# Will this change to a Trainium2 kernel pass its check?

The kernel runs 4 model parts in a row (aimv2, gmlpb, mamba370, rnnt) on the 8 cores of one Trainium2 chip. It is written with Tile and Bass and kept as a source tree under src/, which a build step joins into one file. The check builds it, runs it in the instruction-level simulator with the race detector on, and compares the outputs with a reference. The source before the change passes.

## The change

~~~diff
--- a/src/aimv2/attention.py
+++ b/src/aimv2/attention.py
@@ -105,7 +105,7 @@
         columns = vectors.turn(k, k.bank[1:3])
         lane, c = turned[2]
         lane.hold(nc.tensor, c)
-        warm(k, k.bank[3], 7)
+        warm(k, k.bank[3], 5)
         finished(k, "goff", *added[2:])
         finished(k, ["wsum", "wdiag", "prow"], (k.pe, counts[3]))
         finished(k, "wposT", *turned[2:])
--- a/src/aimv2/dense.py
+++ b/src/aimv2/dense.py
@@ -8,7 +8,7 @@
 from src.gmlpb.loads import constants
 from src.gmlpb.position import Turn, pad
 from src.mamba370 import weights
-ISSUE = {1: "down01", 2: "win1", 4: "win2", 5: "win0"}
+ISSUE = {1: "down01", 2: "win1", 4: "win2", 5: "down11"}
 def dense(k):
     nc = k.nc
     with section(k, "aimv2_dense"):
@@ -49,35 +49,31 @@
         k.dve.hold(nc.tensor, ready[-2])
         pieces = [(k.bank[0], slice(0, 384)), (k.bank[4], slice(384, 512))]
         counts = [first_sums(k, 0, bank, cols=cols, late=(gate_up.GROUPS[-1][0], ready[-1])) for bank, cols in pieces]
-        sums = gate_up.later(k, 0, (k.bank[1], k.bank[2]))
-        ready = dense_in.norm_in(k, [(lambda i=i, p=p: first_out(k, 0, *p, counts[i]), p[1]) for i, p in enumerate(pieces)], k.bank[4])
-        k.stream.issue("down10")
-        nc.scalar.preload_act_table_set(GELU)
-        left = gate_up.later_out(k, 0, (k.bank[1], k.bank[2]), sums)
         k.io[0].hold(nc.tensor, rows)
         k.io[0].hold(nc.vector, rows)
-        done = dense_in.second_half(k, ready, [k.bank[b] for b in (0, 4, 1)], left)
+        seconds = k.bank[5:8]
+        dense_in.open_second(k, seconds)
+        ready = dense_in.norm_in(k, [(lambda i=i, p=p: first_out(k, 0, *p, counts[i]), p[1]) for i, p in enumerate(pieces)], k.bank[4])
+        nc.scalar.preload_act_table_set(GELU)
+        done = dense_in.second_half(k, ready, seconds)
         nc.scalar.preload_act_table_set(LN_EXP)
         c = dense_in.norm_second(k, done)
         ready = dense_in.rstd_second(k, c)
         send = dense_in.scale_second(k, ready)
         finished(k, "gvn", (k.dve, send))
         nc.scalar.preload_act_table_set(GELU)
-        banks = [k.bank[b] for b in (3, 6, 7)]
-        k.act.hold(nc.tensor, done[0])
+        banks = [k.bank[b] for b in (3, 0, 1)]
         counts = dense_in.first_half(k, banks)
-        k.pe.hold(nc.sync, counts[-1])
-        k.stream.issue("down11")
-        k.act.hold(nc.tensor, done[2])
-        turn.tiles(k.bank[0:2], 2)
-        sums = gate_up.later(k, 1, (k.bank[2], k.bank[4]))
-        dense_in.gelu_first(k, counts, banks)
-        gelued = k.act.n
+        k.act.hold(nc.tensor, done[1])
+        turn.tiles(seconds[0:2], 2)
+        sums = gate_up.later(k, 0, (k.bank[2], k.bank[4]))
+        gelued = list(dense_in.gelu_first(k, counts, banks))
         for _ in range(2):
             turned = turn.copy(nc.vector, k.dve)
-        end = gate_up.later_out(k, 1, (k.bank[2], k.bank[4]), sums)
+        end = gate_up.later_out(k, 0, (k.bank[2], k.bank[4]), sums)
         finished(k, "wposT", turned)
-        finished(k, ["bank0", "bank1"], turned)
-        finished(k, "bank2", (k.dve, end))
-        finished(k, "bank3", (k.act, gelued))
+        for b, c in zip((3, 0, 1), gelued):
+            finished(k, f"bank{b}", (k.act, c))
+        finished(k, ["bank2", "bank4"], (k.dve, end))
+        finished(k, ["bank5", "bank6"], turned)
 
--- a/src/aimv2/gate_up.py
+++ b/src/aimv2/gate_up.py
@@ -1,10 +1,10 @@
 from src.common.dims import ABC, ACT, ALU, D, OWN
 from src.common.lanes import Ring
 AHEAD = [(0, 3), (3, 3)]
-WHOLE = [(6, 2)]
-PART = [(8, 5), (13, 5), (18, 4)]
+WHOLE = [(6, 2), (8, 2), (10, 2)]
+PART = [(12, 5), (17, 5)]
 GROUPS = AHEAD + WHOLE + PART
-LATER = [(8, 4), (12, 5), (17, 5)]
+LATER = PART
 FIRST, LAST, ALL = (0, ABC), (ABC, D), (0, OWN)
 def _weight(k, which, f):
     if f < 20:
@@ -57,8 +57,8 @@
     sg_read = {}
     for g, (f0, cnt) in enumerate(GROUPS):
         pair = banks.take(nc.tensor)
-        tokens, width = (FIRST, OWN) if g < 2 else (ALL, OWN) if g < 3 else (FIRST, ABC)
-        read = _sums(k, pair, (f0, cnt), tokens, width, g < 3)
+        tokens, width = (FIRST, OWN) if g < 2 else (ALL, OWN) if g < 5 else (FIRST, ABC)
+        read = _sums(k, pair, (f0, cnt), tokens, width, g < 5)
         sg = k[f"sg{g % 2}"][:].rearrange("p i t -> p (i t)")[:, 0:width * cnt].rearrange("p (i t) -> p i t", t=width)
         view = [p[:, 0:width * cnt].rearrange("p (i t) -> p i t", t=width) for p in pair]
         k.pe.hold(nc.scalar, read[0])
--- a/src/aimv2/project.py
+++ b/src/aimv2/project.py
@@ -39,8 +39,9 @@
         view, c = flip(k, bank, k["h2_1"][:], 128, 4)
         k.pe.hold(nc.vector, c)
         gain = column(k, "aimv2_g_m", 8)
-        for t in range(8):
-            last = nc.vector.tensor_scalar(k["h2T"][:, t, ABC:ABC + D], view[:, t % 4, D * (t // 4):D * (t // 4) + D], gain[:, t:t + 1], None, ALU.mult)
+        for n in range(2):
+            tiles = slice(4 * n, 4 * n + 4)
+            last = nc.vector.tensor_tensor(k["h2T"][:, tiles, ABC:ABC + D], view[:, :, D * n:D * n + D], gain[:, tiles].unsqueeze(2).to_broadcast([128, 4, D]), ALU.mult)
         return k.dve, k.dve(last)
     def root(self):
         k, nc, dve, st = self.k, self.k.nc, self.k.dve, self.k["stats2"]
@@ -58,9 +59,11 @@
             k.dve.hold(nc.tensor, self.scaled[n])
             view, c = flip(k, banks[n], k["h2_0"][:, 512 * n:512 * n + 512], ABC, 4)
             k.pe.hold(engine, c)
-            for t in range(4):
-                to, g = k["h2T"][:, 4 * n + t, 0:ABC], gain[:, 4 * n + t:4 * n + t + 1]
-                last = engine.activation(to, view[:, t], ACT.Copy, scale=g) if engine is nc.scalar else engine.tensor_scalar(to, view[:, t], g, None, ALU.mult)
+            if engine is nc.vector:
+                last = engine.tensor_tensor(k["h2T"][:, 4:8, 0:ABC], view, gain[:, 4:8].unsqueeze(2).to_broadcast([128, 4, ABC]), ALU.mult)
+            else:
+                for t in range(4):
+                    last = engine.activation(k["h2T"][:, t, 0:ABC], view[:, t], ACT.Copy, scale=gain[:, t:t + 1])
             out.append((lane, lane(last)))
         return out
 
--- a/src/gmlpb/dense_in.py
+++ b/src/gmlpb/dense_in.py
@@ -19,20 +19,20 @@
     dve.hold(nc.tensor, c)
     view, c = flip(k, bank, xn[:], ABC, 4)
     return flip_out(k, k["ghT"][:], view, c, column(k, "gmlpb_g_a0", 8))
-def second_half(k, ready, banks, free):
+def open_second(k, banks):
+    for j in range(3):
+        k.nc.tensor.matmul(banks[j][0:ABC, :], k["ones"][32:33, 0:ABC], k["brow"][32:33, 512 * j:512 * j + 512], start=True, stop=False)
+def second_half(k, ready, banks):
     nc, pe, act = k.nc, k.pe, k.act
     done = []
     for j in range(3):
         ps = banks[j]
         (name, c0, n), = _weight(k, HALF + 512 * j, 512)
         k.stream.ready(nc.tensor, name)
-        if j == 2:
-            k.dve.hold(nc.tensor, free)
         for kt in range(4):
             k.dve.hold(nc.tensor, ready - 3 + kt)
-            nc.tensor.matmul(ps[0:ABC, :], k["ghT"][:, kt, :], k[name][:, kt, c0:c0 + n], start=kt == 0, stop=False)
-        c = pe(nc.tensor.matmul(ps[0:ABC, :], k["ones"][32:33, 0:ABC], k["brow"][32:33, 512 * j:512 * j + 512], start=False, stop=True))
-        pe.hold(nc.scalar, c)
+            last = nc.tensor.matmul(ps[0:ABC, :], k["ghT"][:, kt, :], k[name][:, kt, c0:c0 + n], start=False, stop=kt == 3)
+        pe.hold(nc.scalar, pe(last))
         done.append(act(nc.scalar.activation(k["gv"][:, 512 * j:512 * j + 512], ps[0:ABC, :], ACT.Gelu_apprx_tanh)))
     return done
 def norm_second(k, done):
@@ -65,5 +65,5 @@
         k.pe.hold(k.nc.scalar, counts[g])
         for i in range(cnt):
             last = k.nc.scalar.activation(k["uT"][:, u0 + i, :], banks[g][:, ABC * i:ABC * i + ABC], ACT.Gelu_apprx_tanh, bias=k["ucols"][:, u0 + i:u0 + i + 1])
-        k.act(last)
+        yield k.act(last)
 
--- a/src/gmlpb/dense_out.py
+++ b/src/gmlpb/dense_out.py
@@ -1,9 +1,10 @@
 from src.aimv2 import gate_up
-from src.aimv2.down import first_out, release, rest_out, rest_sums
+from src.aimv2.down import first_out, release
 from src.common.dims import ABC, ALU, LN_EXP
-from src.common.pe import Feed, warm
+from src.common.pe import warm
 from src.common.section import behind, finished, section
 from src.mamba370.own import norm_in, turned
+from src.rnnt import drive, loop
 def dense_out(k):
     nc, pe, dve = k.nc, k.pe, k.dve
     with section(k, "gmlpb_out"):
@@ -26,14 +27,14 @@
             for t in range(4 * g, 4 * g + 4):
                 mm = nc.tensor.matmul(k.bank[5][0:ABC, :], prod[:, t, :], k[f"wout{t // 6}"][:, t % 6, :], start=False, stop=t == 11)
         c = pe(mm)
-        multiplied = gate_up.later_mul(k, 2, k.bank[0:2])
+        multiplied = gate_up.later_mul(k, 1, (k.bank[3], k.bank[0]))
         finished(k, "hid", (dve, multiplied))
         for h in range(2):
             k.stream.release(f"wout{h}", pe, c)
         pe.hold(nc.vector, c)
         added = dve(nc.vector.tensor_tensor(y[:], k.bank[5][0:ABC, :], k["y0_0"][:, 0:512], ALU.add))
         finished(k, "y1", (dve, added))
-        k.first.take(8)
+        k.first.take(9)
         sent = norm_in(k, added, k.bank[6])
         finished(k, "send4", (dve, sent))
         dve.hold(nc.tensor, multiplied)
@@ -41,15 +42,13 @@
         finished(k, "y1T", (k.act, copied))
         k.first.drain()
         summed = pe.n
-        rest = Feed(rest_sums(k, k.bank[0], 0, 8))
-        rest.drain()
         first_out(k, 1, k.bank[7], count=summed)
-        summed = pe.n
+        state = loop.first(k, k.bank[3])
+        drive.bias_columns(k)
         release(k, 0)
         last = warm(k, k.bank[4], 1, 64)
         k.pool(nc.gpsimd.memset(k["pre"][:, :, 0:4], 0.0))
-        rest_out(k, k.bank[0], summed, "x1_1")
-        finished(k, ["bank0", "bank1", "bank5", "bank6", "bank7"], (pe, summed), (dve, dve.n), (k.act, copied))
+        finished(k, ["bank0", "bank1", "bank3", "bank5", "bank6", "bank7"], (pe, summed), (dve, dve.n), (k.act, copied))
         finished(k, "bank4", (pe, last))
         behind(k)
 
--- a/src/gmlpb/spatial.py
+++ b/src/gmlpb/spatial.py
@@ -5,6 +5,7 @@
 from src.common.section import behind, finished, section
 from src.gmlpb.config import parts
 from src.mamba370.weights import tap_diagonals
+BANKS = (3, 0, 1, 2)
 def spatial(k):
     nc, pe = k.nc, k.pe
     with section(k, "gmlpb_spatial"):
@@ -12,7 +13,7 @@
         copied, started = [], False
         for q in range(2):
             for th in range(2):
-                ps = k.bank[2 * q + th]
+                ps = k.bank[BANKS[2 * q + th]]
                 for c in range(8):
                     for rows, cols in parts(q):
                         mm = nc.tensor.matmul(ps[rows, 0:384], recv[:, c, cols], wposT[:, c, 384 * th:384 * th + 384], start=c == 0, stop=c == 7)
@@ -25,15 +26,16 @@
                 copied.append((k.dve, k.dve(nc.vector.scalar_tensor_tensor(k[f"send3_{q}"][:, 4 * th:4 * th + 4, :], out, k["ucols"][:, 12 + q:13 + q], off, ALU.mult, ALU.add))))
         for q in range(2):
             finished(k, f"send3_{q}", copied[2 * q + 1])
-        for b in range(2, 4):
-            finished(k, f"bank{b}", copied[b])
+        for i in range(2, 4):
+            finished(k, f"bank{BANKS[i]}", copied[i])
         behind(k)
         k.dve.hold(nc.vector)
         tap_diagonals(k)
         k.dve.hold(nc.tensor, copied[1][1])
-        sums = gate_up.later(k, 2, k.bank[0:2])
-        gate_up.later_tanh(k, 2, k.bank[0], sums[0])
+        pair = (k.bank[3], k.bank[0])
+        sums = gate_up.later(k, 1, pair)
+        gate_up.later_tanh(k, 1, pair[0], sums[0])
         k.first = Feed(first_pieces(k, 1, k.bank[7]))
-        k.first.take(4)
+        k.first.take(3)
         finished(k, "bank7", (pe, sums[1]))
 
--- a/src/mamba370/partial.py
+++ b/src/mamba370/partial.py
@@ -14,13 +14,12 @@
         for f in range(2):
             last = g.tensor_scalar(k["mwos"][:, f], k["mwos"][:, f], column(k, "own_g_o", 2)[:, f:f + 1], None, ALU.mult)
         self.s.mark("wo", k.pool, last)
-    def product(self, t):
+    def product(self, t, f):
         k, s, nc = self.k, self.s, self.k.nc
         number, reader = BANKS[t]
         s.need(nc.tensor, "wo", reader)
-        for f in range(2):
-            s.need(nc.tensor, f"F{f}")
-            last = nc.tensor.matmul(k.bank[number][:], k["mwos"][:, f, 128 * t:128 * t + 128], k[f"send5_{f}"][:].rearrange("p c l -> p (c l)"), start=f == 0, stop=f == 1)
+        s.need(nc.tensor, f"F{f}")
+        last = nc.tensor.matmul(k.bank[number][:], k["mwos"][:, f, 128 * t:128 * t + 128], k[f"send5_{f}"][:].rearrange("p c l -> p (c l)"), start=f == 0, stop=f == 1)
         s.mark(f"Y{t}", k.pe, last)
     def out(self, t, engine, lane):
         k, s = self.k, self.s
--- a/src/mamba370/sequence.py
+++ b/src/mamba370/sequence.py
@@ -1,6 +1,5 @@
 from src.common.dims import LN_EXP
 from src.common.lanes import Steps
-from src.common.pe import warm
 from src.common.section import behind, finished, section
 from src.mamba370 import link, steps
 from src.mamba370.mix import Mix
@@ -87,12 +86,12 @@
         mix.finish(0)
         nc.scalar.preload_act_table_set(LN_EXP)
         mix.join(3)
-        s.need(nc.tensor, "behind")
-        warm(k, bank[0], 4)
+        for t in range(4):
+            part.product(t, 0)
         mix.product(3)
         mix.finish(1)
         for t in range(4):
-            part.product(t)
+            part.product(t, 1)
             part.out(t, *(act if t % 2 else dve))
         for b, name in ((1, "Uz1"), (4, "F1"), (5, "X2"), (6, "X3")):
             finished(k, f"bank{b}", s.at[name])
--- a/src/rnnt/drive.py
+++ b/src/rnnt/drive.py
@@ -4,8 +4,7 @@
 GATES = (("r", 0, 4), ("n", 2, 5), ("z", 1, 6))
 def sums(k, bank):
     return k.bank[bank][:, 0:4 * A].rearrange("p (t a) -> p t a", t=4)
-def biases(k, ready):
-    k.dve.hold(k.nc.tensor, ready)
+def biases(k):
     for _, gate, bank in GATES:
         mm(k, sums(k, bank), k["ident"][:], k["rbias"][:, 4 * gate:4 * gate + 4].unsqueeze(2).to_broadcast([128, 4, A]), True)
 def bias_columns(k):
--- a/src/rnnt/last.py
+++ b/src/rnnt/last.py
@@ -5,14 +5,12 @@
 from src.mamba370 import own
 from src.rnnt import drive, loop, mlp
 LOADS = {0: "rup0", 2: "rup1", 4: "rdn0", 6: "rdn1"}
+REST = (2, 1, 1, 1, 1, 1, 1, 2, 0, 1)
 def last(k):
     nc = k.nc
     with section(k, "last"):
-        nc.scalar.preload_act_table_set(LN_EXP)
-        drive.bias_columns(k)
-        state = loop.first(k, k.bank[5])
-        drive.biases(k, state)
-        first_n = loop.early(k, state)
+        drive.biases(k)
+        first_n = loop.early(k)
         padded = k.pool(nc.gpsimd.memset(k["trC"][:], 0.0))
         gained = own.gained(k)
         product = Feed(own.w_out(k, gained, k.bank[2]))
@@ -23,7 +21,7 @@
         ready = own.add(k, scale, k.bank[2], k.pe.n, "y2T0")
         driven = drive.drive(k, ready)
         k.pool.hold(nc.vector, padded)
-        at, rest = {}, Feed(rest_sums(k, k.bank[0], 8, 22))
+        at, rest = {}, Feed(rest_sums(k, k.bank[0], 0, 22))
         def between(i):
             if i in LOADS:
                 k.pe.hold(nc.sync)
@@ -32,11 +30,10 @@
                 at["rows"] = own.rows(k, at.get("second", ready), k.bank[2], f"y2T{i // 4}")
             if i in (1, 2):
                 at["sums"] = own.add_up(k, i - 1, k.bank[3])
-            if i:
-                rest.take(1)
-            if i == 7:
+            rest.take(REST[i])
+            if i == 9:
                 at["rest"] = k.pe.n
-                release(k, 1, 2)
+                release(k, 0, 1, 2)
             if i == 8:
                 mlp.early(k, k.dve.n)
             if i == 9:
@@ -46,7 +43,7 @@
                 own.rows_out(k, at["rows"], k.bank[2], i // 4)
             if i == 2:
                 at["second"] = own.add(k, scale, k.bank[3], at["sums"], "y2T1")
-            if i == 7:
+            if i == 9:
                 rest_out(k, k.bank[0], at["rest"], "y0_1")
         end = loop.loop(k, driven, first_n, between, after)
         nc.scalar.preload_act_table_set(LN_EXP)
--- a/src/rnnt/loop.py
+++ b/src/rnnt/loop.py
@@ -21,8 +21,7 @@
     k.pe.hold(nc.vector, c)
     dve(nc.vector.tensor_copy(k["h0T"][:], view))
     return dve(nc.vector.tensor_copy(k["state0"][:], view))
-def early(k, ready):
-    k.dve.hold(k.nc.tensor, ready)
+def early(k):
     k.stream.ready(k.nc.tensor, "rback0", "rback1")
     return {bank: _back(k, bank, gate, k["h0T"], 0) for bank, gate in BACK}[N]
 def loop(k, driven, first_n, between, after):
--- a/src/rnnt/plan.py
+++ b/src/rnnt/plan.py
@@ -3,9 +3,9 @@
 from src.common.dims import BF16, F32, SEQ
 from src.rnnt.config import DIM
 PLAN = {
-    "rbias": (W + 44160, [128, 12], BF16),
-    "h0T": (W + 44192, [128, 4, SEQ], BF16),
-    **{n: (W + 44256 + 96 * i, [128, 4, SEQ], F32) for i, n in enumerate(("state0", "state1", "rg", "zg", "ng", "rn", "rn2", "gap", "part"))},
+    "rbias": (W + 46464, [128, 12], BF16),
+    "h0T": (W + 46496, [128, 4, SEQ], BF16),
+    **{n: (W + 46560 + 96 * i, [128, 4, SEQ], F32) for i, n in enumerate(("state0", "state1", "rg", "zg", "ng", "rn", "rn2", "gap", "part"))},
     "trC": (W + 53536, [128, 4, 64], BF16),
     "bmd": (CONST + 1664, [128, DIM], BF16),
     "x3": (W + 54048, [128, 4, 64], F32),
~~~

## Review

The change moves banks, weights order, the rbias/h0T/state addresses and loop.first. Which files make up the source tree, and what are they called?

~~~text
$ wc -l src/*
     1 src/NAME
    78 src/aimv2/attend.py
   118 src/aimv2/attention.py
     8 src/aimv2/config.py
    82 src/aimv2/dense.py
    40 src/aimv2/down.py
    73 src/aimv2/gate_up.py
    28 src/aimv2/loads.py
    44 src/aimv2/norm.py
    46 src/aimv2/plan.py
    65 src/aimv2/project.py
    43 src/aimv2/qkv.py
    40 src/aimv2/scores.py
   206 src/build.py
    19 src/common/arena.py
    40 src/common/consts.py
    10 src/common/dims.py
    22 src/common/exchange.py
    36 src/common/kit.py
    42 src/common/lanes.py
    15 src/common/norms.py
    38 src/common/outputs.py
    40 src/common/pe.py
    31 src/common/section.py
    44 src/common/stream.py
    67 src/common/vectors.py
     7 src/gmlpb/config.py
    68 src/gmlpb/dense_in.py
    54 src/gmlpb/dense_out.py
    30 src/gmlpb/loads.py
    29 src/gmlpb/offset.py
    26 src/gmlpb/plan.py
    30 src/gmlpb/position.py
    38 src/gmlpb/spatial.py
    26 src/main.py
     4 src/mamba370/config.py
    33 src/mamba370/link.py
    14 src/mamba370/loads.py
    52 src/mamba370/mix.py
    70 src/mamba370/own.py
    29 src/mamba370/partial.py
    52 src/mamba370/plan.py
    48 src/mamba370/project.py
   109 src/mamba370/sequence.py
    56 src/mamba370/steps.py
    26 src/mamba370/weights.py
     3 src/rnnt/config.py
    26 src/rnnt/drive.py
    55 src/rnnt/last.py
    12 src/rnnt/loads.py
    61 src/rnnt/loop.py
   100 src/rnnt/mlp.py
    22 src/rnnt/plan.py
    44 src/schedule.py
  2400 total
~~~

The listing gave 54 or so files, with dense.py at 82 lines. What does the dense section do on each engine in the order before the change, and which waits stand ahead of the banks?

~~~text
$ cat -n src/aimv2/dense.py | sed -n '1,80p'
1	from src.aimv2 import gate_up
2	from src.aimv2.down import first_out, first_sums
3	from src.aimv2.project import Own
4	from src.common import vectors
5	from src.common.dims import ACT, GELU, LN_EXP, SILU
6	from src.common.section import finished, section
7	from src.gmlpb import dense_in
8	from src.gmlpb.loads import constants
9	from src.gmlpb.position import Turn, pad
10	from src.mamba370 import weights
11	ISSUE = {1: "down01", 2: "win1", 4: "win2", 5: "win0"}
12	def dense(k):
13	    nc = k.nc
14	    with section(k, "aimv2_dense"):
15	        own, turn = Own(k), Turn(k)
16	        k.stream.issue("wout0")
17	        rows = constants(k, k.io[0])
18	        own.last_sums()
19	        own.sums(0)
20	        own.last_root()
21	        c = own.sums(1)
22	        k.pe.hold(nc.sync, c)
23	        k.stream.issue("wpg")
24	        ready = [own.last_turn(k.bank[6])]
25	        own.root()
26	        turn.tiles(k.bank[4:6], 0)
27	        for lane, c in ready:
28	            lane.hold(nc.tensor, c)
29	        gate_up.ahead(k, 0, (k.bank[0], k.bank[1]))
30	        ready += own.turn((k.bank[7], k.bank[6]))
31	        gate_up.ahead(k, 1, (k.bank[2], k.bank[3]))
32	        k.stream.take(nc.vector)
33	        nc.scalar.preload_act_table_set(SILU)
34	        for _ in range(2):
35	            copied = turn.copy(nc.scalar, k.act)
36	        def behind(g):
37	            if g == 0:
38	                pad(k, nc.vector, k.dve, "wposT")
39	            if g in ISSUE:
40	                k.stream.issue(ISSUE[g])
41	            if g == 1:
42	                weights.halves(k)
43	            if 2 <= g <= 4:
44	                weights.fold(k, g - 2)
45	        ready = gate_up.gate_up(k, ready, behind)
46	        nc.scalar.preload_act_table_set(LN_EXP)
47	        k.act(nc.scalar.activation(k["hf"][:], k["spread"][:, vectors.A_LOG], ACT.Exp))
48	        copied[0].hold(nc.tensor, copied[1])
49	        k.dve.hold(nc.tensor, ready[-2])
50	        pieces = [(k.bank[0], slice(0, 384)), (k.bank[4], slice(384, 512))]
51	        counts = [first_sums(k, 0, bank, cols=cols, late=(gate_up.GROUPS[-1][0], ready[-1])) for bank, cols in pieces]
52	        sums = gate_up.later(k, 0, (k.bank[1], k.bank[2]))
53	        ready = dense_in.norm_in(k, [(lambda i=i, p=p: first_out(k, 0, *p, counts[i]), p[1]) for i, p in enumerate(pieces)], k.bank[4])
54	        k.stream.issue("down10")
55	        nc.scalar.preload_act_table_set(GELU)
56	        left = gate_up.later_out(k, 0, (k.bank[1], k.bank[2]), sums)
57	        k.io[0].hold(nc.tensor, rows)
58	        k.io[0].hold(nc.vector, rows)
59	        done = dense_in.second_half(k, ready, [k.bank[b] for b in (0, 4, 1)], left)
60	        nc.scalar.preload_act_table_set(LN_EXP)
61	        c = dense_in.norm_second(k, done)
62	        ready = dense_in.rstd_second(k, c)
63	        send = dense_in.scale_second(k, ready)
64	        finished(k, "gvn", (k.dve, send))
65	        nc.scalar.preload_act_table_set(GELU)
66	        banks = [k.bank[b] for b in (3, 6, 7)]
67	        k.act.hold(nc.tensor, done[0])
68	        counts = dense_in.first_half(k, banks)
69	        k.pe.hold(nc.sync, counts[-1])
70	        k.stream.issue("down11")
71	        k.act.hold(nc.tensor, done[2])
72	        turn.tiles(k.bank[0:2], 2)
73	        sums = gate_up.later(k, 1, (k.bank[2], k.bank[4]))
74	        dense_in.gelu_first(k, counts, banks)
75	        gelued = k.act.n
76	        for _ in range(2):
77	            turned = turn.copy(nc.vector, k.dve)
78	        end = gate_up.later_out(k, 1, (k.bank[2], k.bank[4]), sums)
79	        finished(k, "wposT", turned)
80	        finished(k, ["bank0", "bank1"], turned)
~~~

The listing put gate_up.py at 73 lines. How do _sums, later, later_out, later_mul and the sg tiles depend on GROUPS and LATER, and what sizes do they assume?

~~~text
$ cat -n src/aimv2/gate_up.py | sed -n '1,73p'
1	from src.common.dims import ABC, ACT, ALU, D, OWN
2	from src.common.lanes import Ring
3	AHEAD = [(0, 3), (3, 3)]
4	WHOLE = [(6, 2)]
5	PART = [(8, 5), (13, 5), (18, 4)]
6	GROUPS = AHEAD + WHOLE + PART
7	LATER = [(8, 4), (12, 5), (17, 5)]
8	FIRST, LAST, ALL = (0, ABC), (ABC, D), (0, OWN)
9	def _weight(k, which, f):
10	    if f < 20:
11	        name = f"{('gate', 'up')[which]}{f // 4}"
12	        return name, k[name][:, :, 128 * (f % 4):128 * (f % 4) + 128]
13	    return "gu5", k["gu5"][:, which, :, 128 * (f - 20):128 * (f - 20) + 128]
14	def _sums(k, pair, tiles, tokens, width, free=True):
15	    (f0, cnt), (t0, n) = tiles, tokens
16	    for f in range(f0, f0 + cnt):
17	        counts = []
18	        for which in range(2):
19	            name, w = _weight(k, which, f)
20	            k.stream.ready(k.nc.tensor, name)
21	            at = width * (f - f0) + (t0 if width == OWN else 0)
22	            for kt in range(8):
23	                last = k.nc.tensor.matmul(pair[which][:, at:at + n], w[:, kt, :], k["h2T"][:, kt, t0:t0 + n], start=kt == 0, stop=kt == 7)
24	            if f == f0 + cnt - 1 or f % 4 == 3:
25	                counts.append(k.pe(last))
26	        if free and (f % 4 == 3 or f == 21):
27	            for m in ("gate", "up") if f < 20 else ():
28	                k.stream.release(f"{m}{f // 4}", k.pe, k.pe.n)
29	            if f == 21:
30	                k.stream.release("gu5", k.pe, k.pe.n)
31	    return counts
32	def ahead(k, g, pair):
33	    _sums(k, pair, AHEAD[g], LAST, OWN, False)
34	def later(k, g, pair):
35	    return _sums(k, pair, LATER[g], LAST, D)
36	def _tokens(g, bank):
37	    return bank[:, 0:D * LATER[g][1]].rearrange("p (i t) -> p i t", t=D)
38	def later_tanh(k, g, bank, count):
39	    k.pe.hold(k.nc.scalar, count)
40	    k.dve.hold(k.nc.scalar)
41	    return k.act(k.nc.scalar.activation(k["dth"][:, 0:LATER[g][1]], _tokens(g, bank), ACT.Tanh, scale=0.5))
42	def later_mul(k, g, pair, count=0):
43	    nc, (f0, cnt) = k.nc, LATER[g]
44	    part = k["dpart"][:, 0:cnt]
45	    k.dve(nc.vector.scalar_tensor_tensor(part, k["dth"][:, 0:cnt], 1.0, _tokens(g, pair[0]), ALU.add, ALU.mult))
46	    k.pe.hold(nc.vector, count)
47	    k.dve.hold(nc.vector)
48	    return k.dve(nc.vector.scalar_tensor_tensor(k["hid"][:, f0:f0 + cnt, ABC:OWN], part, 0.5, _tokens(g, pair[1]), ALU.mult, ALU.mult))
49	def later_out(k, g, pair, counts):
50	    k.act.hold(k.nc.vector, later_tanh(k, g, pair[0], counts[0]))
51	    return later_mul(k, g, pair, counts[1])
52	def gate_up(k, ready, behind):
53	    nc, act, dve, hid = k.nc, k.act, k.dve, k["hid"]
54	    banks = Ring([(k.bank[2 * i], k.bank[2 * i + 1]) for i in range(2)])
55	    for lane, c in ready:
56	        lane.hold(nc.tensor, c)
57	    sg_read = {}
58	    for g, (f0, cnt) in enumerate(GROUPS):
59	        pair = banks.take(nc.tensor)
60	        tokens, width = (FIRST, OWN) if g < 2 else (ALL, OWN) if g < 3 else (FIRST, ABC)
61	        read = _sums(k, pair, (f0, cnt), tokens, width, g < 3)
62	        sg = k[f"sg{g % 2}"][:].rearrange("p i t -> p (i t)")[:, 0:width * cnt].rearrange("p (i t) -> p i t", t=width)
63	        view = [p[:, 0:width * cnt].rearrange("p (i t) -> p i t", t=width) for p in pair]
64	        k.pe.hold(nc.scalar, read[0])
65	        if g >= 2:
66	            dve.hold(nc.scalar, sg_read[g - 2])
67	        c = act(nc.scalar.activation(sg, view[0], ACT.Silu))
68	        act.hold(nc.vector, c)
69	        k.pe.hold(nc.vector, read[1])
70	        sg_read[g] = dve(nc.vector.tensor_tensor(hid[:, f0:f0 + cnt, 0:width], sg, view[1], ALU.mult))
71	        banks.give((act, c), (dve, sg_read[g]))
72	        behind(g)
73	    return [sg_read[g] for g in range(len(GROUPS))]
~~~

The listing put src/common/stream.py at 44 lines. In which order are streamed weights issued, and what does issue, ready and release wait for?

~~~text
$ cat -n src/common/stream.py | sed -n '1,44p'
1	from src.common.arena import RING, SLOT, SLOTS
2	from src.common.lanes import Lane
3	from src.common.section import finished
4	class Stream:
5	    def __init__(self, k, loads, slots):
6	        self.k, self.loads, self.next = k, loads, 0
7	        self.lane = [Lane(k.tc, f"slot{s}") for s in range(SLOTS + 1)]
8	        self.slot = {load[0]: s for load, s in zip(loads, slots, strict=True)}
9	        self.holder, self.freed = {}, set()
10	        self.credit, self.arrival = {}, {}
11	        k.lanes += self.lane
12	        k.loose |= set(self.lane)
13	    def restart(self):
14	        self.credit, self.arrival = {}, {}
15	    def take(self, engine):
16	        name, shape, _ = self.loads[self.next]
17	        s = self.slot[name]
18	        old = self.holder.get(s)
19	        assert old is None or old in self.freed, f"{name} would overwrite {old}, which is still in use"
20	        for lane, count in self.credit.pop(s, ()):
21	            lane.hold(engine, count)
22	        self.holder[s] = name
23	        self.next += 1
24	        return self.k.place(name, RING + SLOT * s, shape)
25	    def issue(self, upto):
26	        k = self.k
27	        while upto not in self.holder.values() or self.holder[self.slot[upto]] != upto:
28	            name, _, parts = self.loads[self.next]
29	            t, lane = self.take(k.nc.sync), self.lane[self.slot[name]]
30	            for where, src in parts(k):
31	                lane.dma(k.nc.sync.dma_start(out=t[where], in_=src))
32	            self.arrival[name] = lane.n
33	            finished(k, name, (lane, lane.n))
34	    def ready(self, engine, *names):
35	        for name in names:
36	            if name in self.arrival:
37	                self.lane[self.slot[name]].hold(engine, self.arrival[name])
38	    def release(self, name, lane, count, last=True):
39	        s = self.slot[name]
40	        arrived = [(self.lane[s], self.arrival[name])] if name in self.arrival else []
41	        finished(self.k, name, *arrived, (lane, count))
42	        if last:
43	            self.credit[s] = ((lane, count),)
44	            self.freed.add(name)
~~~

The listing put src/schedule.py at 44 lines. Does it hold tables of stream slots, lifetimes of tiles or the order of the sections that the change leaves untouched?

~~~text
$ cat -n src/schedule.py | sed -n '1,44p'
1	from src.aimv2 import loads as aimv2_loads
2	from src.aimv2.attention import attention
3	from src.aimv2.dense import dense
4	from src.common import exchange, outputs
5	from src.common.dims import ABC
6	from src.gmlpb import loads as gmlpb_loads
7	from src.gmlpb.dense_out import dense_out
8	from src.gmlpb.spatial import spatial
9	from src.mamba370 import loads as mamba_loads
10	from src.mamba370.sequence import sequence
11	from src.rnnt.last import last
12	from src.rnnt import loads as rnnt_loads
13	LOADS = [*gmlpb_loads.POSITION, *aimv2_loads.FIRST, mamba_loads.W_IN[0], gmlpb_loads.W_OUT[0], *mamba_loads.W_IN[1:], *aimv2_loads.DOWN[0],
14	         *gmlpb_loads.W_IN, *aimv2_loads.DOWN[1][:2], gmlpb_loads.W_OUT[1], aimv2_loads.DOWN[1][2], mamba_loads.W_OUT[2], *mamba_loads.W_OUT[:2], *rnnt_loads.GATES[2:],
15	         *rnnt_loads.GATES[:2], *rnnt_loads.DENSE]
16	SLOT = [*range(14), 1,
17	        0, 14, 2, 3,
18	        4, 5, 6,
19	        7, 0, 2,
20	        8, 9,
21	        10, 11,
22	        0, 13, 12,
23	        2, 7, 1, 14,
24	        10, 3, 4, 8, 0]
25	def run(k):
26	    attention(k)
27	    turn = "R e S t -> S e R t"
28	    exchange.send(k, (k["recv1a"][:], k["send1a"][:], turn), (k["recv1b"][:], k["send1b"][:], turn))
29	    dense(k)
30	    exchange.send(k, (k["recv2"][0:ABC], k["gvn"][:].rearrange("p (s f) -> p s f", s=8), "R t S f -> S t R f"))
31	    spatial(k)
32	    exchange.send(k, *[(k[f"recv3_{q}"][:], k[f"send3_{q}"][:], "R f S t -> S f R t") for q in range(2)])
33	    dense_out(k)
34	    exchange.send(k, (k["recv4"][:], k["send4"][:], "R p q l -> S p R q l"))
35	    arrived = k.nc.gpsimd.tensor_copy(k["ghalf"][0:1, 0:1], k["recv4"][0:1, 0, 0, 0:1])
36	    early = outputs.gather_early(k, arrived)
37	    sequence(k)
38	    exchange.send(k, *[(k[f"recv5_{f}"][:], k[f"send5_{f}"][:], "R p S l -> S p R l") for f in range(2)])
39	    arrived = k.nc.gpsimd.tensor_copy(k["ghalf"][0:1, 1:2], k["recv5_1"][0:1, 0, 0:1])
40	    with k.tc.issue_after(arrived.ins):
41	        exchange.send(k, *[(k[f"recvb_{i}"][:], k[f"sendb_{i}"][:], "R p S q l -> S p R q l") for i in range(2)])
42	    outputs.store_early(k, *early)
43	    last(k)
44	    outputs.late(k, arrived)
~~~

lanes.py stands at 42 lines in the listing. How do hold, Ring and Steps count and skip waits?

~~~text
$ cat -n src/common/lanes.py | sed -n '1,42p'
1	class Lane:
2	    def __init__(self, tc, name):
3	        self.sem, self.n, self.seen = tc.alloc_semaphore(name), 0, {}
4	    def restart(self):
5	        self.n, self.seen = 0, {}
6	    def __call__(self, inst, by=1):
7	        inst.then_inc(self.sem, by)
8	        self.n += by
9	        return self.n
10	    def dma(self, inst):
11	        return self(inst, 16)
12	    def hold(self, engine, count=None):
13	        count = self.n if count is None else count
14	        if count > self.seen.get(engine.engine, 0):
15	            engine.wait_ge(self.sem, count)
16	            self.seen[engine.engine] = count
17	class Ring:
18	    def __init__(self, items):
19	        self.items, self.turn = list(items), -1
20	        self.credit = [None] * len(self.items)
21	    def take(self, *engines):
22	        self.turn += 1
23	        credit = self.credit[self.turn % len(self.items)]
24	        for lane, count in credit or ():
25	            for engine in engines:
26	                lane.hold(engine, count)
27	        return self.items[self.turn % len(self.items)]
28	    def give(self, *credit):
29	        self.credit[self.turn % len(self.items)] = credit
30	class Steps:
31	    def __init__(self, k):
32	        self.k, self.at, self.reader = k, {}, {}
33	    def need(self, engine, *names):
34	        for name in names:
35	            lane, count = self.at[name]
36	            lane.hold(engine, count)
37	    def mark(self, name, lane, inst):
38	        self.at[name] = (lane, lane(inst))
39	    def take(self, engine, buffer, reader):
40	        if buffer in self.reader:
41	            self.need(engine, self.reader[buffer])
42	        self.reader[buffer] = reader
~~~

The change replaces Feed(rest_sums(k, bank, 0, 8)) and (8, 22) by (0, 22) with REST. What do first_pieces, first_out, first_sums, rest_sums, rest_out and release in down.py yield?

~~~text
$ cat -n src/aimv2/down.py | sed -n '1,40p'
1	from src.common.dims import ABC, ALU, D
2	from src.common.pe import Feed
3	from src.common.section import finished
4	TILES = 22
5	def first_pieces(k, n, bank, lo=0, hi=TILES, cols=slice(0, 512), late=(TILES, 0)):
6	    nc = k.nc
7	    for f in range(lo, hi):
8	        if f == late[0]:
9	            k.dve.hold(nc.tensor, late[1])
10	        k.stream.ready(nc.tensor, f"down{n}{f // 8}")
11	        last = nc.tensor.matmul(bank[0:ABC, cols], k["hid"][:, f, 0:ABC], k[f"down{n}{f // 8}"][:, f % 8, cols], start=f == lo, stop=f == hi - 1)
12	        if f == hi - 1:
13	            k.pe(last)
14	        yield
15	def first_sums(k, *args, **kwargs):
16	    Feed(first_pieces(k, *args, **kwargs)).drain()
17	    return k.pe.n
18	def first_out(k, n, bank, cols=slice(0, 512), count=None):
19	    k.pe.hold(k.nc.vector, count)
20	    place = slice(512 * n + cols.start, 512 * n + cols.stop)
21	    c = k.dve(k.nc.vector.tensor_tensor(k["y0_0"][:, place], bank[0:ABC, cols], k["x1_0"][:, place], ALU.add))
22	    finished(k, "y0_0", (k.dve, c))
23	    return c
24	def rest_sums(k, bank, lo, hi):
25	    nc = k.nc
26	    for f in range(lo, hi):
27	        for n in range(2):
28	            k.stream.ready(nc.tensor, f"down{n}{f // 8}")
29	            last = nc.tensor.matmul(bank[D * n:D * n + D, :], k["hid"][:, f, ABC:ABC + D], k[f"down{n}{f // 8}"][:, f % 8, :], start=f == lo, stop=f == hi - 1)
30	        if f == hi - 1:
31	            k.pe(last)
32	        if f % 2:
33	            yield
34	def release(k, *pieces):
35	    for j in pieces:
36	        for n in range(2):
37	            k.stream.release(f"down{n}{j}", k.pe, k.pe.n)
38	def rest_out(k, bank, count, name):
39	    k.pe.hold(k.nc.vector, count)
40	    finished(k, name, (k.dve, k.dve(k.nc.vector.tensor_tensor(k[name][:], bank[:], k["x1_1"][:], ALU.add))))
~~~

The change gives the loop in last.py the REST schedule. What is the present order in last.py?

~~~text
$ cat -n src/rnnt/last.py | sed -n '1,55p'
1	from src.aimv2.down import release, rest_out, rest_sums
2	from src.common.dims import LN_EXP, SIGMOID
3	from src.common.pe import Feed, warm
4	from src.common.section import behind, finished, section
5	from src.mamba370 import own
6	from src.rnnt import drive, loop, mlp
7	LOADS = {0: "rup0", 2: "rup1", 4: "rdn0", 6: "rdn1"}
8	def last(k):
9	    nc = k.nc
10	    with section(k, "last"):
11	        nc.scalar.preload_act_table_set(LN_EXP)
12	        drive.bias_columns(k)
13	        state = loop.first(k, k.bank[5])
14	        drive.biases(k, state)
15	        first_n = loop.early(k, state)
16	        padded = k.pool(nc.gpsimd.memset(k["trC"][:], 0.0))
17	        gained = own.gained(k)
18	        product = Feed(own.w_out(k, gained, k.bank[2]))
19	        product.take()
20	        scale = own.scale(k, gained, k.bank[3])
21	        product.drain()
22	        nc.scalar.preload_act_table_set(SIGMOID)
23	        ready = own.add(k, scale, k.bank[2], k.pe.n, "y2T0")
24	        driven = drive.drive(k, ready)
25	        k.pool.hold(nc.vector, padded)
26	        at, rest = {}, Feed(rest_sums(k, k.bank[0], 8, 22))
27	        def between(i):
28	            if i in LOADS:
29	                k.pe.hold(nc.sync)
30	                k.stream.issue(LOADS[i])
31	            if i in (0, 4):
32	                at["rows"] = own.rows(k, at.get("second", ready), k.bank[2], f"y2T{i // 4}")
33	            if i in (1, 2):
34	                at["sums"] = own.add_up(k, i - 1, k.bank[3])
35	            if i:
36	                rest.take(1)
37	            if i == 7:
38	                at["rest"] = k.pe.n
39	                release(k, 1, 2)
40	            if i == 8:
41	                mlp.early(k, k.dve.n)
42	            if i == 9:
43	                warm(k, k.bank[2], 2)
44	        def after(i):
45	            if i in (0, 4):
46	                own.rows_out(k, at["rows"], k.bank[2], i // 4)
47	            if i == 2:
48	                at["second"] = own.add(k, scale, k.bank[3], at["sums"], "y2T1")
49	            if i == 7:
50	                rest_out(k, k.bank[0], at["rest"], "y0_1")
51	        end = loop.loop(k, driven, first_n, between, after)
52	        nc.scalar.preload_act_table_set(LN_EXP)
53	        end = mlp.mlp(k, end)
54	        finished(k, "y3", (k.dve, end))
55	        behind(k)
~~~

Hazards open: (a) seven groups put group 6 on banks 0 and 1 (gate_up.py line 54), while dense.py line 49 holds PE for ready[-2] alone before bank 0 is rewritten; (b) slots 8 and 9 at the earlier issue; (c) rbias, h0T and state addresses; (d) counts of Feed; (e) bank 3 live across spatial and dense_out; (f) the lost DVE holds in biases and early. For (c): where do the tiles of the mamba370 part lie relative to W + 46464 up to W + 47424, the end of part after nine tiles of 96 bytes from W + 46560?

~~~text
$ cat -n src/mamba370/plan.py | sed -n '1,52p'
1	from src.common.arena import CONST, EXTRA, RECV
2	from src.common.arena import WORK as W
3	from src.common.dims import AB, BF16, CORES, F32
4	from src.mamba370.config import DIM, T
5	PLAN = {
6	    "dtap": (W + 41856, [128, 16, 128], BF16),
7	    "dskip": (W + 45952, [128, 2, 128], BF16),
8	    "hn": (W + 16896, [AB, 512], BF16),
9	    "mjunk": (W + 17920, [AB, 512], BF16),
10	    "send4": (W + 18944, [128, 4, AB], BF16),
11	    "mstats": (W + 64896, [128, 8], F32),
12	    "recv4": (RECV + 8704, [128, CORES, 4, AB], BF16),
13	    "mhT": (W + 20448, [128, 4, T], BF16),
14	    "pre": (W + 24544, [128, 4, 516], BF16),
15	    "u": (W + 28672, [128, 4, T], BF16),
16	    "zs": (W + 9728, [128, 2, T], BF16),
17	    **{n: (CONST + 2688 + 64 * i, [128, 4, 4], F32) for i, n in enumerate(("xb", "ab", "da", "runp"))},
18	    "parts": (CONST + 3744, [128, 4, 12], BF16),
19	    "runt": (CONST + 3840, [128, 4, 4], F32),
20	    "run3": (W + 47872, [12, T], BF16),
21	    "runc": (W + 51968, [128, 4, 4], F32),
22	    "dtc": (W + 52032, [128, 4, 4], F32),
23	    "vd": (W + 52096, [128, 4, 4, 64], BF16),
24	    "gt": (W + 54144, [128, 1280], BF16),
25	    "fd0": (W + 56704, [128, 1280], BF16),
26	    "fd1": (W + 16896, [128, 1280], BF16),
27	    "lt0": (W + 59264, [128, 1280], BF16),
28	    "lt1": (W + 61824, [128, 1280], BF16),
29	    "dg0": (W + 6144, [128, 4, 128], F32),
30	    "dg1": (W + 49920, [128, 4, 128], F32),
31	    "th0": (W, [128, T], BF16),
32	    "th1": (W + 1024, [128, T], BF16),
33	    "th2": (W + 2048, [128, T], BF16),
34	    "th3": (W + 3072, [128, T], BF16),
35	    "send5_0": (EXTRA + 6144, [128, CORES, AB], BF16),
36	    "send5_1": (EXTRA + 7168, [128, CORES, AB], BF16),
37	    "recv5_0": (RECV + 12800, [128, CORES, AB], BF16),
38	    "recv5_1": (RECV + 13824, [128, CORES, AB], BF16),
39	    "sendb_0": (W, [128, CORES, 2, AB], BF16),
40	    "sendb_1": (W + 2048, [128, CORES, 2, AB], BF16),
41	    "recvb_0": (RECV, [128, CORES, 2, AB], BF16),
42	    "recvb_1": (RECV + 2048, [128, CORES, 2, AB], BF16),
43	    "gfull": (W + 20480, [128, 2, CORES, AB], BF16),
44	    "mg": (W + 24576, [128, 2, CORES, AB], BF16),
45	    "sq": (W + 26624, [128, 2, CORES, AB], BF16),
46	    "y2": (W + 22528, [AB, DIM], BF16),
47	    "y1T": (W + 19712, [128, 4, AB], BF16),
48	    "mrs": (W + 6144, [128, AB], F32),
49	    "mpart": (W + 6400, [128, 4, AB], F32),
50	    "y2T0": (W + 7424, [128, 4, AB], BF16),
51	    "y2T1": (W + 8192, [128, 4, AB], BF16),
52	}
~~~

(c) dskip is placed at W + 45952 and run3 at W + 47872, around the new tiles. For (d) and (f): which loads do GATES and DENSE of rnnt name, and where are the h0 and rbias tiles read?

~~~text
$ grep -rnE 'rup|rdn|GATES|DENSE|"h0"|"rbias"|def take|def drain|\"h0T\"|def bias_columns' src
src/aimv2/norm.py:39:    def drain(self, i):
src/aimv2/attention.py:116:        finished(k, ["brows", "blhs", "spread", "h0"], (vector_lane, rows), (k.act, spread), (k.pe, counts[3]))
src/aimv2/scores.py:7:    def take(self, name, reader):
src/schedule.py:14:         *gmlpb_loads.W_IN, *aimv2_loads.DOWN[1][:2], gmlpb_loads.W_OUT[1], aimv2_loads.DOWN[1][2], mamba_loads.W_OUT[2], *mamba_loads.W_OUT[:2], *rnnt_loads.GATES[2:],
src/schedule.py:15:         *rnnt_loads.GATES[:2], *rnnt_loads.DENSE]
src/common/stream.py:15:    def take(self, engine):
src/common/lanes.py:21:    def take(self, *engines):
src/common/lanes.py:39:    def take(self, engine, buffer, reader):
src/common/vectors.py:19:    "h0": (CONST + 1664, [SEQ, 512], BF16),
src/common/vectors.py:55:    lane.dma(start(out=k["h0"][:], in_=ins["rnnt_h0"]))
src/common/pe.py:23:    def take(self, n=1):
src/common/pe.py:34:    def drain(self):
src/rnnt/drive.py:4:GATES = (("r", 0, 4), ("n", 2, 5), ("z", 1, 6))
src/rnnt/drive.py:9:    for _, gate, bank in GATES:
src/rnnt/drive.py:10:        mm(k, sums(k, bank), k["ident"][:], k["rbias"][:, 4 * gate:4 * gate + 4].unsqueeze(2).to_broadcast([128, 4, A]), True)
src/rnnt/drive.py:11:def bias_columns(k):
src/rnnt/drive.py:12:    return k.dve(k.nc.vector.tensor_copy(k["rbias"][:], column(k, "rnnt_b_in", 12)))
src/rnnt/drive.py:18:    for name, gate, bank in GATES:
src/rnnt/last.py:7:LOADS = {0: "rup0", 2: "rup1", 4: "rdn0", 6: "rdn1"}
src/rnnt/loop.py:20:    view, c = flip(k, bank, k["h0"][:], SEQ, 4)
src/rnnt/loop.py:22:    dve(nc.vector.tensor_copy(k["h0T"][:], view))
src/rnnt/loop.py:27:    return {bank: _back(k, bank, gate, k["h0T"], 0) for bank, gate in BACK}[N]
src/rnnt/mlp.py:61:    k.stream.ready(nc.tensor, "rup0", "rup1", "rdn0", "rdn1")
src/rnnt/mlp.py:69:                last = nc.tensor.matmul(bank[:, 64 * i:64 * i + 64], k[f"rup{f // 8}"][:, kt, 128 * (f % 8):128 * (f % 8) + 128], k["rhT"][:, kt], start=kt == 0, stop=kt == 3)
src/rnnt/mlp.py:92:            last = _rows(k, j, slice(0, 256), k["rhid"][:, f, :], k[f"rdn{f // 8}"][:, f % 8, 256 * j:256 * j + 256], False, f == 15)
src/rnnt/mlp.py:94:    for name in ("rwo", "rup0", "rup1", "rdn0", "rdn1"):
src/rnnt/plan.py:6:    "rbias": (W + 44160, [128, 12], BF16),
src/rnnt/plan.py:7:    "h0T": (W + 44192, [128, 4, SEQ], BF16),
src/rnnt/loads.py:6:GATES = [(f"rin{h}", [128, 2, 3, 512], _gates("rnnt_w_in", h)) for h in range(2)]
src/rnnt/loads.py:7:GATES += [(f"rback{h}", [128, 2, 3, 512], _gates("rnnt_w_back", h)) for h in range(2)]
src/rnnt/loads.py:8:DENSE = [("rwo", [128, 4, 512], _plain("rnnt_w_o", 0, 512, 0, 512))]
src/rnnt/loads.py:9:DENSE += [(f"rup{h}", [128, 4, 1024], _plain("rnnt_w_mup", 1024 * h, 1024, 0, 512)) for h in range(2)]
src/rnnt/loads.py:10:DENSE += [(f"rdn{h}", [128, 8, 512], _plain("rnnt_w_mdown", 0, 512, 1024 * h, 1024 * h + 1024)) for h in range(2)]
~~~

For (a): position.py is where Turn.copy and Turn.tiles live, as dense.py line 9 imports them. Is there any later ACT count that PE waits for before first_sums?

~~~text
$ cat -n src/gmlpb/position.py | sed -n '1,30p'
1	from src.common.dims import A, AB, ABC, BF16
2	def pad(k, engine, lane, name):
3	    return lane(engine.memset(k[name][ABC:128], 0.0))
4	def permute(k, tiles):
5	    g = k.nc.gpsimd
6	    for t in tiles:
7	        name = f"wp{t // 4}"
8	        k.stream.ready(g, name)
9	        src, out = k[name][:, t % 4, :], k[f"wpp{t}"]
10	        g.tensor_copy(out[:, :, 0:A].rearrange("p c (i j) -> p c i j", i=10), src[:, 0:480].rearrange("p (i c j) -> p c i j", i=10, c=8))
11	        g.tensor_copy(out[:, :, A:AB], src[:, 480:512].rearrange("p (c r) -> p c r", c=8))
12	        c = k.pool(g.tensor_copy(out[:, :, AB:ABC], src[:, 512:768].rearrange("p (c r) -> p c r", c=8)))
13	        if t % 4 == 3:
14	            k.stream.release(name, k.pool, c)
15	class Turn:
16	    def __init__(self, k):
17	        self.k, self.open = k, []
18	    def tiles(self, banks, first):
19	        k = self.k
20	        for t, bank in enumerate(banks, first):
21	            ps = bank[:].bitcast(BF16)[0:ABC, 0:768].rearrange("p (c t) -> p c t", c=8)
22	            for c in range(8):
23	                last = k.nc.tensor.transpose(ps[:, c], k[f"wpp{t}"][:, c, :], k["ident"][0:ABC, 0:ABC])
24	            self.open.append((t, ps, k.pe(last)))
25	    def copy(self, engine, lane):
26	        k = self.k
27	        t, ps, count = self.open.pop(0)
28	        k.pe.hold(engine, count)
29	        copy = engine.copy if engine is k.nc.scalar else engine.tensor_copy
30	        return lane, lane(copy(k["wposT"][0:ABC, :, ABC * t:ABC * t + ABC], ps))
~~~

For (d): pe.py defines Feed, flip, flip_out and mm. How many pieces does take advance?

~~~text
$ cat -n src/common/pe.py | sed -n '1,40p'
1	from src.common.dims import ALU, BF16
2	def mm(k, out, lhsT, rhs, start, stop=False):
3	    return k.nc.tensor.matmul(out, lhsT, rhs, start=start, stop=stop, skip_group_check=True)
4	def flip(k, bank, src, n, tiles, width=128):
5	    step = 1024 // tiles
6	    ps = bank[:].bitcast(BF16).rearrange("p (t n) -> p t n", n=step)
7	    for t in range(tiles):
8	        last = k.nc.tensor.transpose(ps[0:width, t, 0:n], src[:, width * t:width * t + width], k["ident"][0:n, 0:n])
9	    return ps[0:width, :, 0:n], k.pe(last)
10	def flip_out(k, out, view, count, cols=None):
11	    k.pe.hold(k.nc.vector, count)
12	    if cols is None:
13	        return k.dve(k.nc.vector.tensor_copy(out, view))
14	    tiles = view.shape[1]
15	    for t in range(tiles):
16	        c = k.dve(k.nc.vector.tensor_scalar(out[:, t, :], view[:, t, :], cols[:, t:t + 1], cols[:, tiles + t:tiles + t + 1], ALU.mult, ALU.add))
17	    return c
18	class Feed:
19	    def __init__(self, *pieces):
20	        self.queue = list(pieces)
21	    def add(self, *pieces):
22	        self.queue += pieces
23	    def take(self, n=1):
24	        for i in range(n):
25	            while self.queue:
26	                try:
27	                    next(self.queue[0])
28	                    break
29	                except StopIteration:
30	                    self.queue.pop(0)
31	            else:
32	                return i
33	        return n
34	    def drain(self):
35	        while self.take():
36	            pass
37	def warm(k, bank, n, columns=512):
38	    for _ in range(n):
39	        last = k.nc.tensor.matmul(bank[:, 0:columns], k["ones"][:], k["ones"][:, 0:1].to_broadcast([128, columns]), start=True, stop=True)
40	    return k.pe(last)
~~~

New hazard (g): rnnt loads line 9 and SLOT put rup1 in slot 4 of down00, issued at step 2 before f 6 and 7. Each piece of rest_sums covers two f, so REST[0] = 2 and REST[1] = 1 at steps 0 and 1 cover f 0 to 5. Does the run report the reuse of bank 0, or the reuse of slot 4?

## Verdict

1. GROUPS grows from six entries to seven. The Ring in gate_up.py line 54 alternates banks 0/1 and 2/3, so the last group moves from banks 2/3 to banks 0/1.
2. Before, dense.py line 49 held PE for ready[-2], the group on banks 0/1, so bank 0 was free. Now ready[-2] is group 5, on banks 2/3. first_sums writes bank 0 from f=0; ready[-1] is held at f=17 (down.py line 8). Nothing read orders the Silu of group 6 on bank 0 (gate_up.py line 67) before that write. copied is an earlier ACT count. This hazard weighs most: it likely fires.
3. Slot 4: release(k, 0) stays in dense_out, but f 0 to 7 now run in last. Each piece of rest_sums covers two f, so REST[0] = 2 and REST[1] = 1 at steps 0 and 1 cover f 0 to 5. At step 2 rup1 is loaded into slot 4, down00's, before f 6 and 7 read it. This likely fires too, later.
4. Closed: gate2/up2 are released at f=11 in group 4, before down10/down11. rbias, h0T and states end at W+47424, below run3 at W+47872, and start at the end of dskip, W+46464.
5. Open: the lost DVE holds in biases and early; project.py; bank 3 in spatial.
6. Outcome: data race.

Forecast: data race.

## The check

~~~text
tile_stack_aimv2_gmlpb_mamba370_rnnt.py: 52 modules, 2240 lines
E   concourse.bass_interp.WorkerRaceCondition: Worker process crashed during simulation: 1 (exit code 1), 2 (exit code 1), 3 (exit code 1), 4 (exit code 1), 5 (exit code 1), 6 (exit code 1), 7 (exit code 1), 8 (exit code 1)
E   Worker 1 raised bass_rust.PsumBankConflict: PSUM bank conflict (core 0): PE WRITE(bank0) and the earlier Activation READ(bank0) both use PSUM bank 0, partitions 0-31, and nothing orders them: the earlier instruction is Activation instruction #103 and engine PE is only synchronized with Activation instructions through #102. Two engines may not access one 2048-byte PSUM bank within the same 32-partition quadrant at the same time, reads included and whether or not their bytes overlap (here partitions 0-127 on Activation and 0-95 on PE): the bank is one single-ported RAM per partition and the hardware does not arbitrate. On trn2 the NEFF runs to completion and NRT reports TRAINIUM_NC_ERROR_TYPE_PSUM_COLLISION (NRT_EXEC_COMPLETED_WITH_ERR, code 1004), a colliding read can return corrupted data and a colliding Activation or DVE write is mostly dropped; measured for every pairing of a PE write, an Activation read or write and a DVE read or write in one block, clean across quadrants and across banks. Order the two with a semaphore wait, or put them on different banks. (neuron-cc's schedu
E   Prior Instruction I-2007 : ACT Activation wait:S[dve]>=97 out=[dt.bfloat16@timed_kernel/sg0_1600_set:[[480, 128], [1, 480]]] in=[dt.float32@bank0_set:[[512, 128], [1, 480]], 0, 1, 0] func=ActivationFunctionType.Silu  update:S[act]++1 layer=timed_kernel
E   Current Instruction I-2016 :  PE Matmult wait:S[slot4]>=32 out=[dt.float32@bank0_set:[[512, 96], [1, 384]]] in=[dt.bfloat16@timed_kernel/down00_1662_set:[[4096, 128], [1, 384]], dt.bfloat16@timed_kernel/hid_1549_set:[[3520, 128], [1, 96]]] start_tensor_calc=True stop_tensor_calc=False tile_size=(128, 128) tile_position=(0, 0)  layer=timed_kernel
E   Prior READ AP: PhysicalAccessPattern(ap=[[512, 128], [1, 480]], offset=0, dtype=dt.float32, dynamic_ap_info=None, memref='bank0', memsetref='bank0_set', shape_register=None, bass_ap=None)
E   Current WRITE AP: PhysicalAccessPattern(ap=[[512, 96], [1, 384]], offset=0, dtype=dt.float32, dynamic_ap_info=None, memref='bank0', memsetref='bank0_set', shape_register=None, bass_ap=None)
E   Prior Instruction Traceback:
E     File "test_sim_stack_aimv2_gmlpb_mamba370_rnnt.py", line 1161, in test_tile_stack_aimv2_gmlpb_mamba370_rnnt
E       _rtest()
E     File "test_sim_stack_aimv2_gmlpb_mamba370_rnnt.py", line 867, in test_tile_stack_aimv2_gmlpb_mamba370_rnnt
E       _ret = tile_stack_aimv2_gmlpb_mamba370_rnnt_kernel(tc, ins, outs)
E     File "src/main.py:26, in tile_stack_aimv2_gmlpb_mamba370_rnnt_kernel
E       schedule__run(k)
E     File "src/schedule.py:29, in schedule__run
E       aimv2_dense__dense(k)
E     File "src/aimv2/dense.py:45, in aimv2_dense__dense
E       ready = aimv2_gate_up__gate_up(k, ready, behind)
E     File "src/aimv2/gate_up.py:67, in aimv2_gate_up__gate_up
E       c = act(nc.scalar.activation(sg, view[0], common_dims__ACT.Silu))
E   Current Instruction Traceback:
E     File "test_sim_stack_aimv2_gmlpb_mamba370_rnnt.py", line 1161, in test_tile_stack_aimv2_gmlpb_mamba370_rnnt
E       _rtest()
E     File "test_sim_stack_aimv2_gmlpb_mamba370_rnnt.py", line 867, in test_tile_stack_aimv2_gmlpb_mamba370_rnnt
E       _ret = tile_stack_aimv2_gmlpb_mamba370_rnnt_kernel(tc, ins, outs)
E     File "src/main.py:26, in tile_stack_aimv2_gmlpb_mamba370_rnnt_kernel
E       schedule__run(k)
E     File "src/schedule.py:29, in schedule__run
E       aimv2_dense__dense(k)
E     File "src/aimv2/dense.py:51, in aimv2_dense__dense
E       counts = [aimv2_down__first_sums(k, 0, bank, cols=cols, late=(aimv2_gate_up__GROUPS[-1][0], ready[-1])) for bank, cols in pieces]
E     File "src/aimv2/down.py:16, in aimv2_down__first_sums
E       common_pe__Feed(aimv2_down__first_pieces(k, *args, **kwargs)).drain()
E     File "src/common/pe.py:35, in drain
E       while self.take():
E     File "src/common/pe.py:27, in take
E       next(self.queue[0])
E     File "src/aimv2/down.py:11, in aimv2_down__first_pieces
E       last = nc.tensor.matmul(bank[0:common_dims__ABC, cols], k["hid"][:, f, 0:common_dims__ABC], k[f"down{n}{f // 8}"][:, f % 8, cols], start=f == lo, stop=f == hi - 1)
E   (The other workers' errors are in this exception's `raised`, and on stderr.)
1 failed
~~~

## Finding the cause

The run reported bank 0, not slot 4: the Silu of gate_up.py line 67 against the first_sums matmul of dense.py line 51. Slot 4 stays open, since the run ended before last. Banks 2 and 3 belong to group 5, which ready[-2] covers. Does the check get past dense when the first piece is summed in bank 3?

The message names PsumBankConflict on bank 0: ACT Silu at gate_up.py line 67 reads it, and the PE matmul of down.py line 11, called from dense.py line 51, writes it unordered. GROUPS has seven entries after the change, so in the Ring of gate_up.py line 54 group 6 takes banks 0 and 1 and group 5 takes banks 2 and 3. dense.py line 49 holds PE for ready[-2], group 5, and ready[-1] is held at f=17 alone. With six entries ready[-2] was the group on banks 0 and 1. The change to WHOLE and PART set it off. Bank 3 is covered by ready[-2]: the DVE multiply of group 5 reads it there. The next use of bank 3, first_half, comes on PE after a hold which follows first_out on DVE.

~~~diff
--- a/src/aimv2/dense.py
+++ b/src/aimv2/dense.py
@@ -47,7 +47,7 @@
         k.act(nc.scalar.activation(k["hf"][:], k["spread"][:, vectors.A_LOG], ACT.Exp))
         copied[0].hold(nc.tensor, copied[1])
         k.dve.hold(nc.tensor, ready[-2])
-        pieces = [(k.bank[0], slice(0, 384)), (k.bank[4], slice(384, 512))]
+        pieces = [(k.bank[3], slice(0, 384)), (k.bank[4], slice(384, 512))]
         counts = [first_sums(k, 0, bank, cols=cols, late=(gate_up.GROUPS[-1][0], ready[-1])) for bank, cols in pieces]
         k.io[0].hold(nc.tensor, rows)
         k.io[0].hold(nc.vector, rows)
~~~

The bank 0 conflict should be gone and the dense section should run through. The check as a whole likely still fails in the section last: rup1 goes into slot 4 at step 2, before the down00 reads of f 6 and 7, likely as a race or a conflicting read.

~~~text
tile_stack_aimv2_gmlpb_mamba370_rnnt.py: 52 modules, 2240 lines
E   concourse.bass_interp.WorkerRaceCondition: Worker process crashed during simulation: 1 (exit code 1), 2 (exit code 1), 3 (exit code 1), 4 (exit code 1), 5 (exit code 1), 6 (exit code 1), 7 (exit code 1), 8 (exit code 1)
E   Worker 1 raised bass_rust.RaceCondition: Single-core race (core 0)
E   READ(timed_kernel/down00_1662) without proper synchronization with prior op WRITE(timed_kernel/rup1_4299) that updates slot4 to 48, but this READ only waited on slot4 >= 32. The prior op is SDMA packets on HWDGE queue of SP (qSPDynamicHW) engines 0,1,2,3,4,5,6,7,8,9,10,11,12,13,14,15 (#85 on engine 0).
E   Prior Instruction I-4300 :  SP DMACopy wait:S[slot4]>=32 out=[dt.bfloat16@timed_kernel/rup1_4299_set:[[4096, 128], [1024, 4], [1, 256]]] in=[dt.bfloat16@rnnt_w_mup_set+1024:[[2048, 128], [262144, 4], [1, 256]]] queue=qSPDynamicHW mode=Copy oob_is_err=True cce_op=AluOpType.bypass single_packet=False ant_dge_precooked=True  update:S[slot4]+=16 layer=timed_kernel
E   Current Instruction I-4312 :  PE Matmult out=[dt.float32@bank0_set:[[512, 64], [1, 512]]] in=[dt.bfloat16@timed_kernel/down00_1662_set+3072:[[4096, 128], [1, 512]], dt.bfloat16@timed_kernel/hid_1549_set+1056:[[3520, 128], [1, 64]]] start_tensor_calc=False stop_tensor_calc=False tile_size=(128, 64) tile_position=(0, 0)  layer=timed_kernel
E   Prior WRITE AP: PhysicalAccessPattern(ap=[[4096, 128], [1024, 4], [1, 256]], offset=0, dtype=dt.bfloat16, dynamic_ap_info=None, memref='timed_kernel/rup1_4299', memsetref='timed_kernel/rup1_4299_set', shape_register=None, bass_ap=None)
E   Current READ AP: PhysicalAccessPattern(ap=[[4096, 128], [1, 512]], offset=3072, dtype=dt.bfloat16, dynamic_ap_info=None, memref='timed_kernel/down00_1662', memsetref='timed_kernel/down00_1662_set', shape_register=None, bass_ap=None)
E   Shadow view of prior WRITE:2470
E   Shadow view of current READ:2477
E   Prior Instruction Traceback:
E     File "test_sim_stack_aimv2_gmlpb_mamba370_rnnt.py", line 1161, in test_tile_stack_aimv2_gmlpb_mamba370_rnnt
E       _rtest()
E     File "test_sim_stack_aimv2_gmlpb_mamba370_rnnt.py", line 867, in test_tile_stack_aimv2_gmlpb_mamba370_rnnt
E       _ret = tile_stack_aimv2_gmlpb_mamba370_rnnt_kernel(tc, ins, outs)
E     File "src/main.py:26, in tile_stack_aimv2_gmlpb_mamba370_rnnt_kernel
E       schedule__run(k)
E     File "src/schedule.py:43, in schedule__run
E       rnnt_last__last(k)
E     File "src/rnnt/last.py:48, in rnnt_last__last
E       end = rnnt_loop__loop(k, driven, first_n, between, after)
E     File "src/rnnt/loop.py:56, in rnnt_loop__loop
E       between(i)
E     File "src/rnnt/last.py:28, in between
E       k.stream.issue(rnnt_last__LOADS[i])
E     File "src/common/stream.py:31, in issue
E       lane.dma(k.nc.sync.dma_start(out=t[where], in_=src))
E   Current Instruction Traceback:
E     File "test_sim_stack_aimv2_gmlpb_mamba370_rnnt.py", line 1161, in test_tile_stack_aimv2_gmlpb_mamba370_rnnt
E       _rtest()
E     File "test_sim_stack_aimv2_gmlpb_mamba370_rnnt.py", line 867, in test_tile_stack_aimv2_gmlpb_mamba370_rnnt
E       _ret = tile_stack_aimv2_gmlpb_mamba370_rnnt_kernel(tc, ins, outs)
E     File "src/main.py:26, in tile_stack_aimv2_gmlpb_mamba370_rnnt_kernel
E       schedule__run(k)
E     File "src/schedule.py:43, in schedule__run
E       rnnt_last__last(k)
E     File "src/rnnt/last.py:48, in rnnt_last__last
E       end = rnnt_loop__loop(k, driven, first_n, between, after)
E     File "src/rnnt/loop.py:56, in rnnt_loop__loop
E       between(i)
E     File "src/rnnt/last.py:33, in between
...
E     File "src/aimv2/down.py:29, in aimv2_down__rest_sums
E       last = nc.tensor.matmul(bank[common_dims__D * n:common_dims__D * n + common_dims__D, :], k["hid"][:, f, common_dims__ABC:common_dims__ABC + common_dims__D], k[f"down{n}{f // 8}"][:, f % 8, :], start=f == lo, stop=f == hi - 1)
E   caused by RuntimeError: in instruction I-4312: OpDebugInfo(OpDebugInfoData { op_name: None, tensorizer_id: None, filename: Some("tile_stack_aimv2_gmlpb_mamba370_rnnt.py"), lineno: Some(980), bass_funcname: Some("aimv2_down__rest_sums"), kernel_name: Some("test_tile_stack_aimv2_gmlpb_mamba370_rnnt:timed_kernel"), 
E   (The other workers' errors are in this exception's `raised`, and on stderr.)
1 failed
~~~

The check got past dense; it then stopped on rup1 in slot 4 against the down00 read. The sum in bank 0 now ends at step 9, while mlp.early runs at step 8. Which banks and tiles does mlp.py write, and after which waits?

~~~text
$ cat -n src/rnnt/mlp.py | sed -n '1,80p'
1	from src.common.dims import ACT, ALU, SEQ, STEPS
2	from src.common.pe import mm, warm
3	from src.common.norms import rstd
4	from src.common.vectors import column
5	from src.rnnt.config import DIM, EARLY
6	def _input(k):
7	    return k.bank[7][:, 0:256].rearrange("p (j t) -> p j t", j=4)
8	def _trail(k, lo, hi, last):
9	    for j in range(4):
10	        for kt in range(4):
11	            out = mm(k, _input(k)[:, j, lo:hi], k["rwo"][:, kt, 128 * j:128 * j + 128], k["trC"][:, kt, lo:hi], False, last and kt == 3)
12	    return k.pe(out)
13	def early(k, ready):
14	    k.dve.hold(k.nc.tensor, ready)
15	    k.stream.ready(k.nc.tensor, "rwo")
16	    mm(k, _input(k), k["ident"][:], k["y2T0"][:], True)
17	    _trail(k, 0, EARLY, False)
18	def norm(k, c):
19	    nc, pe, act, dve = k.nc, k.pe, k.act, k.dve
20	    x, wide = _input(k), lambda t: t.unsqueeze(1).to_broadcast([128, 4, 64])
21	    bo = column(k, "rnnt_b_o", 4).unsqueeze(2).to_broadcast([128, 4, 64])
22	    warm(k, k.bank[2], 1)
23	    pe.hold(nc.vector, c)
24	    c = dve(nc.vector.tensor_tensor(k["rxb"][:], x, bo, ALU.add))
25	    dve(nc.vector.tensor_tensor(k["x3"][:], x, bo, ALU.add))
26	    dve.hold(nc.tensor, c)
27	    for j in range(4):
28	        last = nc.tensor.matmul(k.bank[1][:, 0:64], k["ones"][:], k["rxb"][:, j, :], start=j == 0, stop=j == 3)
29	    c = pe(last)
30	    warm(k, k.bank[2], 3)
31	    pe.hold(nc.vector, c)
32	    dve.hold(nc.vector)
33	    c = dve(nc.vector.scalar_tensor_tensor(k["xc"][:], wide(k.bank[1][:, 0:64]), -1 / DIM, k["x3"][:], ALU.mult, ALU.add))
34	    dve.hold(nc.scalar, c)
35	    squared = act(nc.scalar.activation(k["xsq"][:], k["xc"][:], ACT.Square))
36	    low = dve(nc.vector.tensor_tensor(k["xlo"][:], k["x3"][:], k["rxb"][:], ALU.subtract))
37	    dve.hold(nc.vector, c)
38	    for j in range(4):
39	        gained = dve(nc.vector.tensor_scalar(k["xg"][:, j], k["xc"][:, j], column(k, "rnnt_g_m", 4)[:, j:j + 1], None, ALU.mult))
40	    act.hold(nc.tensor, squared)
41	    for j in range(4):
42	        last = nc.tensor.matmul(k.bank[0][:, 0:64], k["ones"][:], k["xsq"][:, j, :], start=j == 0, stop=j == 3)
43	    c = pe(last)
44	    act.hold(nc.vector, rstd(k, k["xrs"][:], k.bank[0][:, 0:64], [(pe, c)], 1 / DIM))
45	    for j in range(2):
46	        _rows(k, j, slice(0, 256), k["ones"][64:65, 0:64], k["bmd"][64:65, 256 * j:256 * j + 256], True)
47	    dve.hold(nc.tensor, low)
48	    for part in ("rxb", "xlo"):
49	        for j in range(4):
50	            _rows(k, j // 2, slice(128 * (j % 2), 128 * (j % 2) + 128), k[part][:, j, :], k["ident"][:], False)
51	    warm(k, k.bank[2], 2)
52	    dve.hold(nc.vector, gained)
53	    g, b = k["xg"], column(k, "rnnt_b_m", 4)
54	    dve(nc.vector.tensor_tensor(g[:], g[:], wide(k["xrs"][:]), ALU.mult))
55	    dve.hold(nc.vector)
56	    for j in range(4):
57	        c = dve(nc.vector.tensor_scalar(k["rhT"][:, j], g[:, j], b[:, j:j + 1], None, ALU.add))
58	    return c
59	def up(k, ready):
60	    nc, pe, act, dve, bias = k.nc, k.pe, k.act, k.dve, column(k, "rnnt_b_mup", 16)
61	    k.stream.ready(nc.tensor, "rup0", "rup1", "rdn0", "rdn1")
62	    done = []
63	    for g in range(4):
64	        bank = k.bank[2 + g]
65	        for i in range(4):
66	            f = 4 * g + i
67	            for kt in range(4):
68	                dve.hold(nc.tensor, ready - 3 + kt)
69	                last = nc.tensor.matmul(bank[:, 64 * i:64 * i + 64], k[f"rup{f // 8}"][:, kt, 128 * (f % 8):128 * (f % 8) + 128], k["rhT"][:, kt], start=kt == 0, stop=kt == 3)
70	        c = pe(last)
71	        out = k["rhid"][:, 4 * g:4 * g + 4, :]
72	        if g % 2:
73	            pe.hold(nc.vector, c)
74	            dve.hold(nc.vector)
75	            dve(nc.vector.tensor_tensor(k["rtmp"][:], bank[:, 0:256].rearrange("p (i t) -> p i t", i=4), bias[:, 4 * g:4 * g + 4].unsqueeze(2).to_broadcast([128, 4, 64]), ALU.add))
76	            dve.hold(nc.vector)
77	            done.append((dve, dve(nc.vector.tensor_scalar(out, k["rtmp"][:], 0.0, None, ALU.max))))
78	        else:
79	            pe.hold(nc.scalar, c)
80	            for i in range(4):
~~~

When does outputs.py read y0_1, which rest_out now writes two steps later?

~~~text
$ cat -n src/common/outputs.py | sed -n '1,38p'
1	from src.common import exchange
2	from src.common.dims import A, AB, ABC, B, BF16, C, CORES, D, SEQ
3	def _tokens(t, n):
4	    a = lambda g: lambda rank: g[0:480, :].rearrange("(i c j) f -> c i j f", c=CORES, j=SEQ)[rank]
5	    b = lambda g: lambda rank: g[480 + B * rank:480 + B * rank + B, :]
6	    c = lambda g: lambda rank: g[512 + C * rank:512 + C * rank + C, :]
7	    return [(a, t[0:A, :]), (b, t[A:AB, :])] + ([(c, t[AB:ABC, :])] if n == ABC else [])
8	def _last(t):
9	    part = lambda n: lambda g: lambda rank: g[D * rank:D * rank + D, 512 * n:512 * n + 512]
10	    return [(part(n), t[D * n:D * n + D, :]) for n in range(2)]
11	def _halves(t):
12	    part = lambda j: lambda g: lambda rank: g.rearrange("(i c s) f -> c i s f", c=CORES, s=SEQ)[rank][:, :, 256 * j:256 * j + 256]
13	    return [(part(j), t[64 * j:64 * j + A]) for j in range(2)]
14	def gather(k, *sets):
15	    out = [k.nc.dram_tensor(name, [rows, cols], BF16) for name, rows, cols, _ in sets]
16	    exchange.to_first(k, *[(g[:], [(place(g[:]), src) for place, src in parts]) for g, (*_, parts) in zip(out, sets)])
17	    return out
18	def store(k, out, g, cols=512, by=16):
19	    with k.tc.If(k.core == 0):
20	        for c in range(0, g.shape[1], cols) if by else [None]:
21	            to, fro = out, g
22	            if by:
23	                to, fro = (t[:, c:c + cols].rearrange("(a b) f -> b a f", b=by) for t in (to, fro))
24	            k.nc.sync.dma_start(out=to, in_=fro)
25	def gather_early(k, after):
26	    with k.tc.issue_after(after.ins):
27	        return gather(k, ("y1_all", 768, 512, _tokens(k["y1"], ABC)), ("y0_all", 768, 1024, _tokens(k["y0_0"], ABC)))
28	def store_early(k, y1, y0):
29	    mark = k.nc.dram_tensor("mark", [1, 16], BF16)
30	    with k.tc.issue_after(k.nc.sync.dma_start(out=mark[:, :], in_=k["recv5_1"][0:1, 0, 0:16]).ins):
31	        store(k, k.outs[1], y1[:])
32	        store(k, k.outs[0][0:768, :], y0[:])
33	def late(k, after):
34	    with k.tc.issue_after(after.ins):
35	        y2, rest, y3 = gather(k, ("y2_all", 512, 1024, _tokens(k["y2"], AB)), ("y0_rest", 512, 1024, _last(k["y0_1"])), ("y3_all", 480, 512, _halves(k["y3"])))
36	    store(k, k.outs[2], y2[:])
37	    store(k, k.outs[0][768:1280, :], rest[:])
38	    store(k, k.outs[3], y3[:], by=None)
~~~

The removed rest_out in dense_out wrote x1_1, which the change leaves as it was for the rest_out to y0_1. Which lines of src/ read or write x1_1 and y0_1, and is either one used twice?

~~~text
$ grep -rnE 'x1_1|y0_1' src
src/aimv2/down.py:40:    finished(k, name, (k.dve, k.dve(k.nc.vector.tensor_tensor(k[name][:], bank[:], k["x1_1"][:], ALU.add))))
src/aimv2/project.py:16:        k.dve.hold(nc.scalar, k.dve(nc.vector.tensor_tensor(k["x1_1"][:], k.bank[2][:], k["xo_1"][:], ALU.add)))
src/aimv2/project.py:17:        self.squared = k.act(nc.scalar.activation(k["h2_1"][:], k["x1_1"][:], ACT.Square, scale=1 / 32, accum_out=st[:, 4:5]))
src/aimv2/project.py:35:        self.last_scaled = k.dve(nc.vector.tensor_scalar(k["h2_1"][:], k["x1_1"][:], st[:, 5:6], None, ALU.mult))
src/aimv2/plan.py:32:    "x1_1": (W + 4096, [128, 512], F32),
src/aimv2/plan.py:37:    "y0_1": (W + 14400, [128, 512], BF16),
src/common/outputs.py:35:        y2, rest, y3 = gather(k, ("y2_all", 512, 1024, _tokens(k["y2"], AB)), ("y0_rest", 512, 1024, _last(k["y0_1"])), ("y3_all", 480, 512, _halves(k["y3"])))
src/rnnt/last.py:47:                rest_out(k, k.bank[0], at["rest"], "y0_1")
~~~

mlp.early writes bank 7 and norm writes bank 0 after ACT and DVE work of step 9; x1_1 is written by no later section. The columns of hid f 0 to 7 at W + 32768 to W + 35328 now live until last. Does rnnt/plan.py put anything there?

~~~text
$ cat -n src/rnnt/plan.py | sed -n '1,22p'
1	from src.common.arena import CONST
2	from src.common.arena import WORK as W
3	from src.common.dims import BF16, F32, SEQ
4	from src.rnnt.config import DIM
5	PLAN = {
6	    "rbias": (W + 46464, [128, 12], BF16),
7	    "h0T": (W + 46496, [128, 4, SEQ], BF16),
8	    **{n: (W + 46560 + 96 * i, [128, 4, SEQ], F32) for i, n in enumerate(("state0", "state1", "rg", "zg", "ng", "rn", "rn2", "gap", "part"))},
9	    "trC": (W + 53536, [128, 4, 64], BF16),
10	    "bmd": (CONST + 1664, [128, DIM], BF16),
11	    "x3": (W + 54048, [128, 4, 64], F32),
12	    "rxb": (W + 55072, [128, 4, 64], BF16),
13	    "rhT": (W + 55584, [128, 4, 64], BF16),
14	    "rtmp": (W + 56096, [128, 4, 64], F32),
15	    "rhid": (W + 57120, [128, 16, 64], BF16),
16	    "y3": (W + 59168, [128, 256], BF16),
17	    "xlo": (W + 59680, [128, 4, 64], BF16),
18	    "xc": (W + 60192, [128, 4, 64], F32),
19	    "xg": (W + 61216, [128, 4, 64], F32),
20	    "xsq": (W + 62240, [128, 4, 64], BF16),
21	    "xrs": (W + 62752, [128, 64], F32),
22	}
~~~

Which banks does own.py write between steps, and does any of them use bank 0 while rest_sums is open in it?

~~~text
$ grep -rnE 'k\.bank\[|bank\[|place\(|def ' src/mamba370/own.py
7:def norm_in(k, ready, bank):
16:def turned(k, ready, bank):
21:def gained(k):
28:def scale(k, ready, bank):
32:            last = mm(k, bank[:, 0:AB], k["ones"][:], k["sq"][:, f, c, :], f == c == 0, f == 1 and c == CORES - 1)
33:    return rstd(k, k["mrs"][:], bank[:, 0:AB], [(k.pe, k.pe(last))], 1 / INNER)
34:def w_out(k, ready, bank):
48:def add_up(k, piece, bank):
53:def _tiles(bank):
54:    return bank[:, 0:4 * AB].rearrange("p (t a) -> p t a", t=4)
55:def add(k, scale, bank, count, name):
62:def rows(k, ready, bank, name):
64:    ps = bank[:].bitcast(BF16)
68:def rows_out(k, count, bank, half):
70:    finished(k, "y2", (k.dve, k.dve(k.nc.vector.tensor_copy(k["y2"][:, 512 * half:512 * half + 512], bank[:].bitcast(BF16)[0:AB, 0:512]))))
~~~

No rnnt tile lies at W + 32768 to W + 35328. For own.py, last.py passes banks 2 and 3. Does the check pass once all eight tiles of down00 and down10 are read in steps 0 and 1?

The message names a RaceCondition: PE reads down00 with slot4 >= 32 while the DMA of rup1, which raises slot4 to 48, writes slot 4. down00 was freed by release(k, 0) in dense_out, so stream.py line 19 lets rup1 in. between(2) holds the sync queue for the PE count and issues rup1 before rest.take. Each piece of rest_sums covers two f, so REST[0] = 2 and REST[1] = 1 cover f 0 to 5 alone, and f 6 and 7 are read from the slot after the issue. The REST line and the range 0 to 22 in last.py set it off. Four pieces by step 1 put f 0 to 7 ahead of the PE count of _back at step 2. Eleven pieces remain in total.

~~~diff
--- a/src/rnnt/last.py
+++ b/src/rnnt/last.py
@@ -5,7 +5,7 @@
 from src.mamba370 import own
 from src.rnnt import drive, loop, mlp
 LOADS = {0: "rup0", 2: "rup1", 4: "rdn0", 6: "rdn1"}
-REST = (2, 1, 1, 1, 1, 1, 1, 2, 0, 1)
+REST = (2, 2, 1, 1, 1, 1, 1, 1, 0, 1)
 def last(k):
     nc = k.nc
     with section(k, "last"):
~~~

The check likely passes. rup1 then waits for a PE count that follows the reads of f 6 and 7, rdn0 at step 4 likewise follows the down10 reads, and the last piece, f 20 and 21, still falls in step 9 before rest_out.

~~~text
tile_stack_aimv2_gmlpb_mamba370_rnnt.py: 52 modules, 2240 lines
Relative error of output 0 in the simulator: 3.594e-03
Relative error of output 1 in the simulator: 5.473e-03
Relative error of output 2 in the simulator: 7.301e-03
Relative error of output 3 in the simulator: 8.547e-03
1 passed
~~~

The fix was run again with one part left out at a time (lines of the changed kernel):
- src/aimv2/dense.py:50: needed; without it: E   concourse.bass_interp.WorkerRaceCondition: Worker process crashed during simulation: 1 (exit code 1), 2 (exit code 1), 3 (exit code 1), 4 (exit code 1), 5 (exit code 1), 6 (exit code 1), 7 (exit c
- src/rnnt/last.py:8: needed; without it: E   concourse.bass_interp.WorkerRaceCondition: Worker process crashed during simulation: 2 (exit code 1), 3 (exit code 1), 4 (exit code 1), 5 (exit code 1), 6 (exit code 1), 7 (exit code 1)

## Why

With seven entries in GROUPS, the Ring in gate_up.py gives the last group banks 0 and 1. The PE hold on ready[-2] in dense.py then covers group 5, on banks 2 and 3, so first_sums wrote bank 0 unordered with the last group's Silu read: PsumBankConflict. Moving that piece to bank 3 removed this report. The next run reported a RaceCondition: last.py issued rup1 into slot 4 at step 2, before the down00 reads of f 6 and 7. With four REST pieces by step 1 the check passed; leaving out either edit failed again. In the source before the change and in the passing version, ready[-2] covered the group on the first piece's bank and the down00 reads preceded the issue of rup1; the first failing version had neither, the second lacked the latter.

Read before the verdict: src/aimv2/dense.py:1-80, src/aimv2/gate_up.py:1-73, src/common/stream.py:1-44, src/schedule.py:1-44, src/common/lanes.py:1-42, src/aimv2/down.py:1-40, src/rnnt/last.py:1-55, src/mamba370/plan.py:1-52, src/gmlpb/position.py:1-30, src/common/pe.py:1-40.
